# Will this change to a Trainium2 kernel pass its check?

The kernel runs 3 model parts in a row (fnetb, mingru, cerebras) on the 8 cores of one Trainium2 chip. It is written with Tile and Bass and kept as a source tree under src/, which a build step joins into one file. The check builds it, runs it in the instruction-level simulator with the race detector on, and compares the outputs with a reference. The source before the change passes.

## The change

~~~diff
--- a/src/common/core.py
+++ b/src/common/core.py
@@ -21,6 +21,7 @@
         self.listed += self.table + self.stream.landed
         self.together = [self.first, self.small, self.late, *self.table]
         self.free = {}
+        self.marks = {}
         self.evacuated = [[] for _ in range(8)]
         self.kept = 0
         self.held = {}
--- a/src/common/stream.py
+++ b/src/common/stream.py
@@ -1,6 +1,6 @@
 from src.common.arena import REGION
 from src.common.tick import Tick, wait, waits
-UNIT, UNITS, SEMS, DEPTH = 1536, REGION["ring"][1] // 1536, 24, 5
+UNIT, UNITS, SEMS, DEPTH = 1536, REGION["ring"][1] // 1536, 24, 6
 class Load:
     def __init__(self, name, source, shape, units, at):
         self.name, self.source, self.shape, self.units, self.at = name, source, shape, units, at
@@ -12,7 +12,7 @@
         self.flying = []
     def list(self, rows):
         for row in rows:
-            if len(row) == 5:
+            if len(row) != 4:
                 self.rows.append(row)
                 continue
             name, source, shape, units = row
@@ -27,7 +27,11 @@
         c = self.core
         for _ in range(min(most, len(self.rows) - self.next)):
             row = self.rows[self.next]
-            if isinstance(row, tuple):
+            if isinstance(row, tuple) and len(row) == 1:
+                if row[0] not in c.marks:
+                    return
+                wait(c.SP, *c.marks[row[0]])
+            elif isinstance(row, tuple):
                 if row[4] not in c.free:
                     return
                 self.hold()
--- a/src/plan.py
+++ b/src/plan.py
@@ -13,9 +13,11 @@
     ins, values = core.ins, core.mem["values"]
     keys = lambda first, last: cerebras.keys(ins, first, last)
     early, later = (lambda a, b: cerebras.values(ins, values, a, b, "values, first half")), (lambda a, b: cerebras.values(ins, values, a, b, "values, second half"))
-    gates = mingru.gates(ins)
-    rows = fnetb.tables(ins) + fnetb.up(ins) + keys(0, 2) + fnetb.down(ins) + keys(2, 8) + gates[:4] + early(0, 8)
-    rows += gates[4:] + mingru.sides(ins) + mingru.up(ins) + mingru.down(ins) + keys(8, 16) + later(8, 16)
-    rows += cerebras.heads(ins) + cerebras.dense(ins)
+    up, down, sides, gated, heads = fnetb.up(ins), fnetb.down(ins), mingru.sides(ins), mingru.up(ins), cerebras.heads(ins)
+    rows = fnetb.tables(ins) + up[:2] + keys(0, 2) + [("pair0",)] + up[2:] + down[:3] + [("shared0",)]
+    rows += down[3:] + keys(2, 7) + [("pair1",)] + keys(7, 8) + mingru.gates(ins) + sides[:3] + [("shared1",)]
+    rows += sides[3:] + early(0, 8) + gated[:2] + [("ends",)] + keys(8, 14) + gated[2:3] + [("pair2",)]
+    rows += gated[3:] + mingru.down(ins) + [("shared2",)] + keys(14, 16) + later(8, 16) + [("pair3",)]
+    rows += heads[:3] + [("rows",)] + heads[3:] + cerebras.dense(ins)
     core.stream.list(rows)
 
--- a/src/schedule.py
+++ b/src/schedule.py
@@ -16,19 +16,17 @@
     plan.stream(c)
     c.turned, c.keys = [], Keys(c)
     gathers = [c.nc.dram_tensor(f"gather{i}", [1024, 768], BF) for i in (0, 1)]
-    with c.section("up to attention"):
+    for e in range(4):
+        c.marks[f"pair{e}"], c.marks[f"shared{e}"] = (c.links.pair[e], 16), (c.links.shared[e], 16)
+    c.marks["ends"] = (c.links.ends, 16)
+    with c.section("all layers"):
         fnet_layer(c)
         gates_part(c, gathers[0])
         gated_part(c)
         attention(c, hand_over(c), gathers[1])
-    stores.store(c, outs[0][:, :], gathers[0][:, :])
-    stores.store(c, outs[1][:, :], gathers[1][:, :])
-    with c.section("output and mlp"):
-        last.load(c)
-        output.exchange(c, output.project(c))
-        c.stream.pump()
-        dense.down(c, dense.up(c, widen.flip(c, widen.normalize(c))))
-        last.finish(c)
+        dense_part(c)
+    for out, gathered in zip(outs, gathers):
+        stores.store(c, out[:, :], gathered[:, :])
     stores.store(c, outs[2][:, :], c.mem["all_y"][:].rearrange("p r d -> p (r d)"))
 def fnet_layer(c):
     tables.load(c)
@@ -94,19 +92,20 @@
     sided = sides.end(c, mem["xt1"], begun)
     carry.exchange(c, joined)
     c.stream.pump()
-    c.keys.flip("aaaaaaaa")
-    counts = trail.trail(c, carry.combine(c, carry.receive(c)), sided)
-    c.keys.flip("aaaa")
+    carried = carry.combine(c, carry.receive(c))
+    c.stream.pump()
+    c.keys.flip("aaaaaa")
+    counts = trail.trail(c, carried, sided)
     c.stream.pump()
     product = lambda s: out.product(c, s, "go", 6, lambda f: (c.dve, counts[s, f]), "out_bias")
     sums.send(c, 2, product(1))
     product(0)
 def gated_part(c):
     mem = c.mem
-    c.keys.flip("aaa")
+    c.keys.flip("aaaaaa")
     summed = sums.receive(c, 2)
     c.stream.pump()
-    c.keys.flip("aaaa")
+    c.keys.flip("aaaaaa")
     ready = turn_over(c, 2, summed, mingru.EPS, False, mem["xt0"], mingru.MLP_GAIN, keep=mem["keep"])
     counts = gated.up(c, mem["xt0"], ready)
     c.stream.pump()
@@ -120,6 +119,7 @@
     wait(c.POOL, c.dve, d)
     keep = c.mem["keep"]
     v = c.links.fan_out(c.links.rows, c.mem["row_in"][:], lambda r: keep[64 * (r % 2) : 64 * (r % 2) + 64, :])
+    c.marks["rows"] = (c.pool, v)
     c.sliced = c.links.fan_out(c.links.slices, c.mem["x_slice"][:], lambda r: keep[:, 192 * (r % 4) : 192 * (r % 4) + 192])
     c.holds(c.pool, *c.names("keep", "row_in", "x_slice"))
     return v
@@ -145,10 +145,10 @@
     mixed = mix.cached(c, weights.columns(c, d, a))
     preload.preload(c, F.Gelu_apprx_tanh)
     mix.exchange(c, mixed)
-    first_used_later(c)
-def first_used_later(c):
-    tensors = c.names("x_sent", "x_own", "all_x", "end_bias", "wide_rows", "h2_t", "hidden3", "partial", "parts", "y_own", "all_y")
-    c.POOL.clobber_nop([c.POOL.lower_ap(t[:]) for t in tensors])
-    c.pool.by(c.POOL.nop())
-    c.holds(c.pool, *tensors)
+def dense_part(c):
+    last.load(c)
+    output.exchange(c, output.project(c))
+    c.stream.pump()
+    dense.down(c, dense.up(c, widen.flip(c, widen.normalize(c))))
+    last.finish(c)
 
~~~

## Review

The diff reworks the load queue in src/common/stream.py: DEPTH goes from 5 to 6 and one-element mark rows now put a wait on c.SP. This look asks how the pump orders row issue, ring reuse and semaphore reuse, and what hold() does before a row.

~~~text
$ cat -n src/common/stream.py | sed -n '1,80p'
1	from src.common.arena import REGION
2	from src.common.tick import Tick, wait, waits
3	UNIT, UNITS, SEMS, DEPTH = 1536, REGION["ring"][1] // 1536, 24, 5
4	class Load:
5	    def __init__(self, name, source, shape, units, at):
6	        self.name, self.source, self.shape, self.units, self.at = name, source, shape, units, at
7	        self.tensor, self.landed, self.ready, self.freed = None, None, 0, None
8	class Stream:
9	    def __init__(self, core):
10	        self.core, self.landed = core, [Tick(core.tc, f"load{i}") for i in range(SEMS)]
11	        self.rows, self.loads, self.by_name, self.next, self.head, self.issued = [], [], {}, 0, 0, 0
12	        self.flying = []
13	    def list(self, rows):
14	        for row in rows:
15	            if len(row) == 5:
16	                self.rows.append(row)
17	                continue
18	            name, source, shape, units = row
19	            if self.head % UNITS + units > UNITS:
20	                self.head += UNITS - self.head % UNITS
21	            load = Load(name, source, shape, units, self.head)
22	            self.head += units
23	            self.rows.append(load)
24	            self.loads.append(load)
25	            self.by_name[name] = load
26	    def pump(self, most=99):
27	        c = self.core
28	        for _ in range(min(most, len(self.rows) - self.next)):
29	            row = self.rows[self.next]
30	            if isinstance(row, tuple):
31	                if row[4] not in c.free:
32	                    return
33	                self.hold()
34	                waits(c.SP, c.free[row[4]])
35	                tick = c.cached[len(self.flying) % len(c.cached)]
36	                self.flying.append((tick, tick.by(c.SP.dma_start(out=row[3], in_=row[1]), 16)))
37	                c.holds(tick, row[2])
38	            elif not self.ring_load(row):
39	                return
40	            self.next += 1
41	    def hold(self):
42	        if len(self.flying) >= DEPTH:
43	            wait(self.core.SP, *self.flying[-DEPTH])
44	    def ring_load(self, load):
45	        c, i = self.core, self.issued
46	        over = [x for x in self.loads[:i] if x.at < load.at + load.units - UNITS and x.at + x.units > load.at - UNITS]
47	        if i >= SEMS:
48	            over.append(self.loads[i - SEMS])
49	        if any(x.freed is None for x in over):
50	            return False
51	        self.hold()
52	        load.tensor = c.mem.place(load.name, "ring", load.at % UNITS * UNIT, load.shape)
53	        for x in over:
54	            wait(c.SP, c.pe, x.freed)
55	        load.landed = self.landed[i % SEMS]
56	        load.ready = load.landed.by(c.SP.dma_start(out=load.tensor[:], in_=load.source), 16)
57	        self.flying.append((load.landed, load.ready))
58	        c.holds(load.landed, load.tensor)
59	        self.issued += 1
60	        return True
61	    def use(self, name):
62	        load = self.by_name[name]
63	        assert load.tensor is not None, f"{name} has not been issued: its place is still taken"
64	        wait(self.core.PE, load.landed, load.ready)
65	        return load.tensor
66	    def free(self, *names):
67	        for name in names:
68	            load = self.by_name[name]
69	            load.freed = self.core.pe.n
70	            self.core.holds(self.core.pe, load.tensor)
~~~

stream.py:41-43 waits for the entry DEPTH back in flying, and line 35 picks a semaphore by len(flying) modulo len(c.cached), so DEPTH 6 matters if c.cached is short. Line 54 waits on freed counts. This look follows the core.py hunk: how long is c.cached, and what do holds, free and section do?

~~~text
$ cat -n src/common/core.py | sed -n '1,80p'
1	from src.common.arena import Arena
2	from src.common.columns import Columns
3	from src.common.exchange import Links
4	from src.common.stream import Stream
5	from src.common.tick import Tick
6	class Core:
7	    def __init__(self, tc, ins, outs):
8	        self.tc, self.nc, self.ins, self.outs = tc, tc.nc, ins, outs
9	        nc = tc.nc
10	        self.PE, self.ACT, self.DVE, self.POOL, self.SP = nc.tensor, nc.scalar, nc.vector, nc.gpsimd, nc.sync
11	        self.pe, self.act, self.dve, self.pool = (Tick(tc, n) for n in ("pe", "act", "dve", "pool"))
12	        self.first, self.small, self.late = (Tick(tc, n) for n in ("first", "small", "late"))
13	        self.cached = [Tick(tc, f"cached{i}") for i in range(6)]
14	        self.table = [Tick(tc, f"table{i}") for i in range(5)]
15	        self.mem = Arena(nc)
16	        self.bank = self.mem.banks
17	        self.columns = Columns(self)
18	        self.stream = Stream(self)
19	        self.links = Links(self)
20	        self.listed = [self.pe, self.act, self.dve, self.pool, self.first, self.small, self.late, *self.cached]
21	        self.listed += self.table + self.stream.landed
22	        self.together = [self.first, self.small, self.late, *self.table]
23	        self.free = {}
24	        self.evacuated = [[] for _ in range(8)]
25	        self.kept = 0
26	        self.held = {}
27	    def section(self, name):
28	        return Section(self, name)
29	    def holds(self, tick, *tensors):
30	        assert tick.n > tick.base, tick.name
31	        self.held.update({(id(t), tick.name): (tick, tick.n, t) for t in tensors})
32	    def names(self, *names):
33	        return [self.mem[n] for n in names]
34	class Section:
35	    def __init__(self, core, name):
36	        self.core, self.name = core, name
37	    def __enter__(self):
38	        c = self.core
39	        for t in c.listed:
40	            t.base, t.seen = t.n, {}
41	        self.done, c.held = {}, {}
42	        self.ctx = c.tc.tile_critical(name=self.name, done=self.done)
43	        return self.ctx.__enter__()
44	    def __exit__(self, *error):
45	        c = self.core
46	        for tick, n, t in c.held.values():
47	            n = tick.n if tick in c.together else n
48	            self.done.setdefault((tick.sem, n - tick.base), []).append(t[:])
49	        for t in c.listed:
50	            if t.n > t.base:
51	                self.done.setdefault((t.sem, t.n - t.base), [])
52	        return self.ctx.__exit__(*error)
~~~

core.py:13 gives six cached semaphores, and DEPTH 6 waits for entry i-6, the last that can share one, so that count is closed. Sections set base at entry. The marks wait on c.links.pair, shared and ends at a fixed 16: does exchange.py, imported at core.py:3, let other increments reach 16?

~~~text
$ cat -n src/common/exchange.py | sed -n '1,75p'
1	from concourse.libnrt import PhysicalAddress
2	from concourse.replica_groups import get_dma_mask_from_physical, logical_to_physical_core_id
3	from src.common.tick import Tick, wait
4	ARMS = 128
5	def route(arm, rank):
6	    there = PhysicalAddress.from_phys(logical_to_physical_core_id(arm.logical - arm.logical % 8 + rank))
7	    return dict(pid=there.pnc, routing_id=there.rid, dma_engine_mask=get_dma_mask_from_physical(arm.pa.phys, there.phys))
8	def engines(to):
9	    return bin(to["dma_engine_mask"]).count("1")
10	class Links:
11	    def __init__(self, core):
12	        tick = lambda name: Tick(core.tc, name, fresh=True)
13	        self.core = core
14	        self.sent, self.lent, self.cast, self.read = (tick(n) for n in ("sent", "lent", "cast", "read"))
15	        self.pair, self.shared = ([tick(f"{n}{e}") for e in range(4)] for n in ("pair", "shared"))
16	        self.ends, self.mix, self.x, self.parts = (tick(n) for n in ("ends_in", "mix_in", "x_in", "parts_in"))
17	        self.rows, self.slices = tick("rows_in"), tick("slices_in")
18	        self.hello = tick("hello")
19	        self.root = [tick(f"root{i}") for i in range(3)]
20	        self.reads = dict.fromkeys(range(8), 0)
21	    def to_pair(self, arrived, read, theirs, mine):
22	        c = self.core
23	        for arm in c.POOL.switch_core_id(n=ARMS):
24	            c.POOL.remote_dma(theirs, mine, arrived.sem, read.sem, **route(arm, arm.logical % 8 ^ 1))
25	        arrived.arrives(16)
26	        read.arrives(16)
27	        return c.pool.by(c.POOL.nop())
28	    def gather(self, arrived, theirs, mine):
29	        self.broadcast(arrived, theirs, mine, repeat="R p f -> S p R f")
30	    def scatter(self, arrived, theirs, mine):
31	        self.broadcast(arrived, theirs, mine, rearrange="R p (S f) -> S p R f")
32	    def broadcast(self, arrived, theirs, mine, **pattern):
33	        c, G = self.core, self.core.POOL
34	        G.remote_dma_broadcast_einops(theirs, mine, arrived.sem, self.cast.sem, **pattern)
35	        self.cast.arrives(G.remote_dma_broadcast_local_sem_inc)
36	        arrived.arrives(16)
37	        wait(G, *self.cast.now)
38	        c.pool.by(G.nop())
39	    def arms(self, send, landed=None):
40	        c, after = self.core, dict(self.reads)
41	        for arm in c.POOL.switch_core_id(n=ARMS):
42	            rank = arm.logical % 8
43	            sent = send(arm, rank)
44	            after[rank] = self.reads[rank] + sent
45	            if sent:
46	                c.POOL.wait_ge(self.read.sem, after[rank])
47	            if landed:
48	                landed(rank)
49	        self.reads = after
50	        return c.pool.by(c.POOL.nop())
51	    def transfer(self, arm, rank, arrived, theirs, mine):
52	        to = route(arm, rank)
53	        self.core.POOL.remote_dma(theirs, mine, arrived.sem, self.read.sem, **to)
54	        return engines(to)
55	    def fan_out(self, arrived, theirs, mine):
56	        G, transfer = self.core.POOL, self.transfer
57	        send = lambda arm, rank: sum(transfer(arm, r, arrived, theirs, mine(r)) for r in range(8)) if rank == 0 else 0
58	        return self.arms(send, lambda rank: G.wait_ge(arrived.sem, 16 if rank < 4 else 8))
59	    def to_root(self, i, theirs, mine):
60	        G, arrived = self.core.POOL, self.root[i]
61	        send = lambda arm, rank: self.transfer(arm, 0, arrived, theirs(rank), mine)
62	        return self.arms(send, lambda rank: G.wait_ge(arrived.sem, 96) if rank == 0 else None)
63	    def greet(self):
64	        c, t = self.core, self.core.mem["hello"]
65	        v = c.dve.by(c.DVE.memset(t[:, 0:8], 0.0))
66	        wait(c.POOL, c.dve, v)
67	        send = lambda arm, rank: self.transfer(arm, rank ^ 1, self.hello, t[:, 8:16], t[:, 0:8])
68	        self.arms(send, lambda rank: c.POOL.wait_ge(self.hello.sem, 16))
69	        c.holds(c.dve, t)
70	        c.holds(c.pool, t)
~~~

exchange.py:21-26 and 33-36 add 16 per call to an arrival semaphore, so each named tick is at 16 only if used once. This look asks, over the whole of src/, where the links, pair and shared, the pumps and the sections are used, and where Tick's wait and fresh are defined.

~~~text
$ grep -rnE 'links\.|\.pair|\.shared|stream\.pump|first_used_later|def wait|fresh|clobber|\.section\(' src
src/schedule.py:19:    with c.section("up to attention"):
src/schedule.py:26:    with c.section("output and mlp"):
src/schedule.py:29:        c.stream.pump()
src/schedule.py:37:    c.stream.pump(most=8)
src/schedule.py:41:    c.stream.pump()
src/schedule.py:44:    c.links.greet()
src/schedule.py:60:    c.stream.pump()
src/schedule.py:65:    c.stream.pump()
src/schedule.py:76:    c.stream.pump()
src/schedule.py:85:    c.links.to_root(0, lambda r: gather[128 * r : 128 * r + 128, :], mem["keep"][:])
src/schedule.py:96:    c.stream.pump()
src/schedule.py:100:    c.stream.pump()
src/schedule.py:108:    c.stream.pump()
src/schedule.py:112:    c.stream.pump()
src/schedule.py:122:    v = c.links.fan_out(c.links.rows, c.mem["row_in"][:], lambda r: keep[64 * (r % 2) : 64 * (r % 2) + 64, :])
src/schedule.py:123:    c.sliced = c.links.fan_out(c.links.slices, c.mem["x_slice"][:], lambda r: keep[:, 192 * (r % 4) : 192 * (r % 4) + 192])
src/schedule.py:129:    c.links.to_root(1, lambda r: gather[128 * r : 128 * r + 128, :], mem["keep"][:])
src/schedule.py:131:    c.stream.pump()
src/schedule.py:134:        c.stream.pump()
src/schedule.py:142:    c.stream.pump()
src/schedule.py:148:    first_used_later(c)
src/schedule.py:149:def first_used_later(c):
src/schedule.py:151:    c.POOL.clobber_nop([c.POOL.lower_ap(t[:]) for t in tensors])
src/common/sums.py:24:        wait(eng, *c.links.sent.now)
src/common/sums.py:28:    c.links.to_pair(c.links.pair[e], c.links.sent, into[:], out[:])
src/common/sums.py:32:    wait(c.PE, *c.links.pair[e].now)
src/common/sums.py:42:    c.links.to_pair(c.links.shared[e], c.links.lent, xt[:, 1], xt[:, 0])
src/common/sums.py:44:    return [ready, [c.links.shared[e].now]]
src/common/flip.py:24:        wait(eng, *c.links.lent.now)
src/common/tick.py:2:    def __init__(self, tc, name, fresh=False):
src/common/tick.py:3:        self.sem = tc.alloc_semaphore(name, fresh=fresh)
src/common/tick.py:15:def wait(eng, tick, value):
src/common/tick.py:19:def waits(eng, pairs):
src/common/exchange.py:12:        tick = lambda name: Tick(core.tc, name, fresh=True)
src/common/exchange.py:15:        self.pair, self.shared = ([tick(f"{n}{e}") for e in range(4)] for n in ("pair", "shared"))
src/mingru/carry.py:28:    c.links.gather(c.links.ends, mem["steps_t"][:], mem["step_t"][:])
src/mingru/carry.py:35:    wait(c.PE, *c.links.ends.now)
src/cerebras/mix.py:24:    waits(c.POOL, [c.links.sent.now, c.links.lent.now])
src/cerebras/mix.py:26:    c.links.gather(c.links.mix, mem["all_mix"][:], mem["mix_t"][:])
src/cerebras/widen.py:9:        wait(eng, *c.links.x.now)
(45 lines in all)
~~~

This look, from the schedule.py hunks, asks in what order loads, pumps, sends and waits are emitted around the mark rows and what the removed section boundary used to order.

~~~text
$ cat -n src/schedule.py | sed -n '12,91p'
12	F = mybir.ActivationFunctionType
13	def run(tc, ins, outs):
14	    c = Core(tc, ins, outs)
15	    plan.place(c)
16	    plan.stream(c)
17	    c.turned, c.keys = [], Keys(c)
18	    gathers = [c.nc.dram_tensor(f"gather{i}", [1024, 768], BF) for i in (0, 1)]
19	    with c.section("up to attention"):
20	        fnet_layer(c)
21	        gates_part(c, gathers[0])
22	        gated_part(c)
23	        attention(c, hand_over(c), gathers[1])
24	    stores.store(c, outs[0][:, :], gathers[0][:, :])
25	    stores.store(c, outs[1][:, :], gathers[1][:, :])
26	    with c.section("output and mlp"):
27	        last.load(c)
28	        output.exchange(c, output.project(c))
29	        c.stream.pump()
30	        dense.down(c, dense.up(c, widen.flip(c, widen.normalize(c))))
31	        last.finish(c)
32	    stores.store(c, outs[2][:, :], c.mem["all_y"][:].rearrange("p r d -> p (r d)"))
33	def fnet_layer(c):
34	    tables.load(c)
35	    consts.load(c)
36	    c.columns.load()
37	    c.stream.pump(most=8)
38	    tables.load_rows(c)
39	    biases.load(c)
40	    prepare.load(c)
41	    c.stream.pump()
42	    consts.build(c)
43	    tables.spread_rows(c)
44	    c.links.greet()
45	    preload.prepare(c)
46	    angles.turn(c, 0)
47	    angles.turn(c, 1)
48	    for k in range(8):
49	        if k + 2 < 8:
50	            angles.turn(c, k + 2)
51	        tokens.add(c, k)
52	    ready = tokens.evacuate(c)
53	    sums.send(c, 0, columns.product(c, 1, ready))
54	    columns.product(c, 0, ready)
55	    preload.preload(c, F.Gelu_apprx_tanh)
56	    c.columns.build()
57	    biases.build(c)
58	    c.keys.flip("aa")
59	    summed = sums.receive(c, 0)
60	    c.stream.pump()
61	    xt = c.mem["xt0"]
62	    c.keys.flip("aaaa")
63	    ready = turn_over(c, 0, summed, fnetb.EPS, True, xt, fnetb.GAIN, fnetb.BIAS)
64	    hid = up.up(c, xt, ready)
65	    c.stream.pump()
66	    sums.send(c, 1, down.product(c, 1, xt, hid))
67	    down.product(c, 0, xt, hid)
68	def turn_over(c, e, ready, eps, centred, xt, gain, bias=None, keep=None):
69	    pieces = norm.halves(c)
70	    v = norm.stats(c, pieces, eps, centred, ready, keep)
71	    return sums.share(c, e, xt, flip(c, xt, norm.scale(c, pieces, centred, v), gain, bias))
72	def gates_part(c, gather):
73	    mem = c.mem
74	    c.keys.flip("aaaaaa")
75	    summed = sums.receive(c, 1)
76	    c.stream.pump()
77	    v = norm.stats(c, norm.halves(c), fnetb.EPS, True, summed)
78	    kept = finish.rows(c, v)
79	    v = finish.mean_square(c, kept, mingru.EPS)
80	    pieces = [mem["keep"][:, 384 * h : 384 * h + 384] for h in (0, 1)]
81	    wait(c.ACT, c.dve, kept[1])
82	    c.keys.flip("aaaaaaaaaaaa")
83	    scaled = norm.scale(c, pieces, False, v)
84	    ready = sums.share(c, 1, mem["xt1"], flip(c, mem["xt1"], scaled, mingru.GAIN))
85	    c.links.to_root(0, lambda r: gather[128 * r : 128 * r + 128, :], mem["keep"][:])
86	    c.holds(c.pool, mem["keep"], gather)
87	    c.holds(c.dve, mem["keep"])
88	    c.holds(c.act, mem["keep"])
89	    preload.preload(c, F.Sigmoid)
90	    waits(c.PE, ready[0])
91	    begun = sides.begin(c, mem["xt1"])
~~~

schedule.py:24-31 runs last.load and output.exchange after a section boundary that the change removes; the grep shows pair, shared and ends sent from sums.py:28, sums.py:42 and carry.py:28. This look asks where pumps stand against sends and uses in the remaining layers, and which tensors first_used_later named.

~~~text
$ cat -n src/schedule.py | sed -n '91,155p'
91	    begun = sides.begin(c, mem["xt1"])
92	    waits(c.PE, ready[1])
93	    joined = carry.join(c, gates.forget_and_feed(c, mem["xt1"], lambda f: None))
94	    sided = sides.end(c, mem["xt1"], begun)
95	    carry.exchange(c, joined)
96	    c.stream.pump()
97	    c.keys.flip("aaaaaaaa")
98	    counts = trail.trail(c, carry.combine(c, carry.receive(c)), sided)
99	    c.keys.flip("aaaa")
100	    c.stream.pump()
101	    product = lambda s: out.product(c, s, "go", 6, lambda f: (c.dve, counts[s, f]), "out_bias")
102	    sums.send(c, 2, product(1))
103	    product(0)
104	def gated_part(c):
105	    mem = c.mem
106	    c.keys.flip("aaa")
107	    summed = sums.receive(c, 2)
108	    c.stream.pump()
109	    c.keys.flip("aaaa")
110	    ready = turn_over(c, 2, summed, mingru.EPS, False, mem["xt0"], mingru.MLP_GAIN, keep=mem["keep"])
111	    counts = gated.up(c, mem["xt0"], ready)
112	    c.stream.pump()
113	    product = lambda s: out.product(c, s, "md", 8, lambda f: (c.dve, counts[f // 2, s]))
114	    sums.send(c, 3, product(1))
115	    product(0)
116	def hand_over(c):
117	    summed = sums.receive(c, 3)
118	    a, d = sums.copy(c, 0, c.mem["keep"], [n for _, n in summed])
119	    wait(c.POOL, c.act, a)
120	    wait(c.POOL, c.dve, d)
121	    keep = c.mem["keep"]
122	    v = c.links.fan_out(c.links.rows, c.mem["row_in"][:], lambda r: keep[64 * (r % 2) : 64 * (r % 2) + 64, :])
123	    c.sliced = c.links.fan_out(c.links.slices, c.mem["x_slice"][:], lambda r: keep[:, 192 * (r % 4) : 192 * (r % 4) + 192])
124	    c.holds(c.pool, *c.names("keep", "row_in", "x_slice"))
125	    return v
126	def attention(c, arrived, gather):
127	    mem = c.mem
128	    prepare.build(c)
129	    c.links.to_root(1, lambda r: gather[128 * r : 128 * r + 128, :], mem["keep"][:])
130	    c.holds(c.pool, mem["keep"], gather)
131	    c.stream.pump()
132	    while c.keys.n < BANKS:
133	        c.keys.flip("ad"[c.keys.n % 2])
134	        c.stream.pump()
135	    ready = intake.flip(c, intake.normalize(c, arrived))
136	    q, k = heads.query_and_key(c, ready)
137	    v = heads.value(c)
138	    preload.preload(c, F.Exp)
139	    multiplied = scores.multiply(c, q, k)
140	    scored = scores.cached(c, c.keys, q)
141	    new = scores.new(c, multiplied)
142	    c.stream.pump()
143	    d, a, spread = weights.rows(c, scored, new)
144	    mix.new(c, spread, v)
145	    mixed = mix.cached(c, weights.columns(c, d, a))
146	    preload.preload(c, F.Gelu_apprx_tanh)
147	    mix.exchange(c, mixed)
148	    first_used_later(c)
149	def first_used_later(c):
150	    tensors = c.names("x_sent", "x_own", "all_x", "end_bias", "wide_rows", "h2_t", "hidden3", "partial", "parts", "y_own", "all_y")
151	    c.POOL.clobber_nop([c.POOL.lower_ap(t[:]) for t in tensors])
152	    c.pool.by(c.POOL.nop())
153	    c.holds(c.pool, *tensors)
~~~

schedule.py:35-91 pumps at lines 37, 41, 60, 65 and 76, with key flips between. The key flip counts are changed by the diff. This look asks which load each flip uses and frees, so that the new order of keys rows against marks can be judged.

~~~text
$ cat -n src/cerebras/keys.py | sed -n '1,60p'
1	from src.common import ring
2	from src.common.tick import wait
3	BANKS = 48
4	class Keys:
5	    def __init__(self, core):
6	        self.core, self.n = core, 0
7	    def flip(self, engines):
8	        c = self.core
9	        out = c.mem["flipped_keys"][:]
10	        for letter in engines:
11	            i, part = divmod(self.n, 3)
12	            w, at = c.stream.use(f"key{i}"), 4 + self.n % 4
13	            bank = ring.take(c, at)
14	            for q in (0, 1):
15	                for s in (0, 1):
16	                    to = bank[:, 256 * q : 256 * q + 256].rearrange("p (f s n) -> p s f n", f=2, s=2)[:, s]
17	                    lhsT = w[:, 2 * part + q, 128 * s : 128 * s + 128]
18	                    ins = c.PE.matmul(to, lhsT=lhsT, rhs=c.mem["ident"][:].rearrange("p (f n) -> p f n", f=2), start=True, stop=True)
19	            v = c.pe.by(ins)
20	            c.holds(c.pe, bank, c.mem["ident"], c.stream.by_name[f"key{i}"].tensor)
21	            if part == 2:
22	                c.stream.free(f"key{i}")
23	            eng, tick = (c.ACT, c.act) if letter == "a" else (c.DVE, c.dve)
24	            wait(eng, c.pe, v)
25	            piece = out[:, 4 * self.n : 4 * self.n + 4, :].rearrange("p f s -> p (f s)")
26	            tick.by(eng.copy(piece, bank[:]) if letter == "a" else eng.tensor_copy(piece, bank[:]))
27	            ring.done(c, at, tick)
28	            c.holds(tick, c.mem["flipped_keys"])
29	            self.n += 1
~~~

The diff moves carry.combine and carry.receive ahead of a pump and of the key flips, and the mark "ends" rests on carry.py:28 and 35. This look asks what stands before that send and what the receive reads and frees.

~~~text
$ cat -n src/mingru/carry.py | sed -n '12,70p'
12	    two = lambda ap: ap.rearrange("p (k f) -> p k f", k=2)
13	    wait(V, c.dve, v)
14	    v = c.dve.by(V.tensor_tensor(two(step[:]), two(first), second[:, 0:6].unsqueeze(1).broadcast_to([128, 2, 6]), op=A.mult))
15	    wait(V, c.dve, v)
16	    v = c.dve.by(V.tensor_tensor(step[:, 6:12], step[:, 6:12], second[:, 6:12], op=A.add))
17	    c.holds(c.dve, step, c.mem["last"])
18	    return v
19	def exchange(core, v):
20	    c, mem = core, core.mem
21	    bank = ring.take(c, 7)
22	    wait(c.PE, c.dve, v)
23	    w = c.pe.by(c.PE.transpose(bank[0:12, 0:128], mem["step"][:], mem["ident32"][:]))
24	    wait(c.DVE, c.pe, w)
25	    v = c.dve.by(c.DVE.tensor_copy(mem["step_t"][:], bank[0:12, 0:128]))
26	    ring.done(c, 7, c.dve)
27	    wait(c.POOL, c.dve, v)
28	    c.links.gather(c.links.ends, mem["steps_t"][:], mem["step_t"][:])
29	    c.holds(c.pe, *c.names("step", "ident32"), bank)
30	    c.holds(c.dve, mem["step_t"])
31	    c.holds(c.pool, mem["step_t"])
32	def receive(core):
33	    c, mem = core, core.mem
34	    bank = ring.take(c, 7)
35	    wait(c.PE, *c.links.ends.now)
36	    for r in range(8):
37	        ins = c.PE.transpose(bank[:, 12 * r : 12 * r + 12], mem["steps_t"][:, r, :], mem["ident32"][0:12, 0:12])
38	    c.holds(c.pe, mem["steps_t"], mem["ident32"], bank)
39	    return c.pe.by(ins)
40	def combine(core, received):
41	    c, V, out = core, core.DVE, core.mem["carries"]
42	    steps = c.bank[7][:, 0:96].rearrange("p (r k) -> p r k", r=8)
43	    both = lambda g, at: steps[:, 2 * g : 2 * g + 2, at : at + 6]
44	    slot = lambda g: out[:, g, :].rearrange("p (h c) -> p h c", h=2)
45	    pid = V.partition_id()
46	    V.memset(out[:, 0, :], 0.0)
47	    wait(V, c.pe, received)
48	    v = c.dve.by(V.tensor_copy(slot(1), both(0, 6)))
49	    for g in (1, 2):
50	        wait(V, c.dve, v)
51	        v = c.dve.by(V.tensor_tensor(slot(g + 1), slot(g), both(g, 0), op=A.mult))
52	        wait(V, c.dve, v)
53	        v = c.dve.by(V.tensor_tensor(slot(g + 1), slot(g + 1), both(g, 6), op=A.add))
54	    ring.done(c, 7, c.dve)
55	    wait(V, c.dve, v)
56	    entering = out[:].rearrange("p g c -> p (g c)")[:, bass.ds(pid * 6, 6)]
57	    first, second = in_order(c, c.mem["carry"], 6)
58	    ends, _ = in_order(c, c.mem["last"], 12)
59	    V.tensor_copy(first, entering)
60	    v = c.dve.by(V.tensor_tensor(second, entering, ends[:, 0:6], op=A.mult))
61	    wait(V, c.dve, v)
62	    v = c.dve.by(V.tensor_tensor(second, second, ends[:, 6:12], op=A.add))
63	    c.holds(c.dve, out, *c.names("carry", "last"))
64	    return v
~~~

carry.py:28 sends the ends and 35 waits before PE reaches the key8 flip, so that side orders ends; keys.py:12 uses key n//3 and 22 frees it at its third part. Open: bytes of the tensors named at schedule.py:150 once the section boundary is gone. This look asks where they are placed and what else is issued on SP.

~~~text
$ grep -rnE 'x_sent|x_own|all_x|end_bias|wide_rows|h2_t|hidden3|"partial|"parts|y_own|all_y|SP\.|\.SP\b|REGION =' src
src/schedule.py:32:    stores.store(c, outs[2][:, :], c.mem["all_y"][:].rearrange("p r d -> p (r d)"))
src/schedule.py:150:    tensors = c.names("x_sent", "x_own", "all_x", "end_bias", "wide_rows", "h2_t", "hidden3", "partial", "parts", "y_own", "all_y")
src/common/arena.py:3:REGION = {"const": (0, 7168), "keys": (7168, 49152), "values": (56320, 49152), "ring": (105472, 67584), "act": (173056, 39744)}
src/common/core.py:10:        self.PE, self.ACT, self.DVE, self.POOL, self.SP = nc.tensor, nc.scalar, nc.vector, nc.gpsimd, nc.sync
src/common/stream.py:34:                waits(c.SP, c.free[row[4]])
src/common/stream.py:36:                self.flying.append((tick, tick.by(c.SP.dma_start(out=row[3], in_=row[1]), 16)))
src/common/stream.py:43:            wait(self.core.SP, *self.flying[-DEPTH])
src/common/stream.py:54:            wait(c.SP, c.pe, x.freed)
src/common/stream.py:56:        load.ready = load.landed.by(c.SP.dma_start(out=load.tensor[:], in_=load.source), 16)
src/common/exchange.py:16:        self.ends, self.mix, self.x, self.parts = (tick(n) for n in ("ends_in", "mix_in", "x_in", "parts_in"))
src/fnetb/tables.py:6:    pid = c.SP.partition_id()
src/fnetb/tables.py:14:                c.table[2 * i].by(c.SP.dma_start(out=mem[name][:, slot, at], in_=source), 16)
src/fnetb/tables.py:16:        c.table[2 * i + 1].by(c.SP.dma_start(out=mem["x_cols"][:, k, :], in_=x[:, k, bass.ds(half * 384, 384)]), 16)
src/fnetb/tables.py:18:    c.table[4].by(c.SP.dma_start(out=mem["x_rows"][:], in_=ins["fnetb_x"][bass.ds(pid * 128, 128), :]), 16)
src/cerebras/widen.py:7:    c, mem, x, rows = core, core.mem, core.mem["all_x"], core.mem["wide_rows"]
src/cerebras/widen.py:27:            ins = c.PE.matmul(c.bank[j][:, 128 * i : 128 * i + 128], lhsT=mem["wide_rows"][:, at : at + 128], rhs=mem["ident"][:], start=True, stop=True)
src/cerebras/widen.py:34:            ins = gained(c, j >= 2, mem["h2_t"][:, k, :], c.bank[j][:, 128 * i : 128 * i + 128], c.columns.col(MLP_GAIN, k), c.columns.col(MLP_BIAS, k))
src/cerebras/widen.py:36:        c.holds(tick, mem["h2_t"], mem["cols"], c.bank[j])
src/cerebras/widen.py:37:    c.holds(c.pe, *c.names("wide_rows", "ident"), *c.bank[0:4])
src/cerebras/plan.py:7:    "raw_in": ("act", 39616, (64, 12), F32), "all_mix": ("act", 25728, (128, 8, 192), BF), "parts": ("act", 25728, (128, 8, 192), BF),
src/cerebras/plan.py:8:    "all_x": ("act", 6144, (128, 8, 102), F32), "x_sent": ("act", 29600, (128, 102), F32), "h_t": ("act", 3072, (128, 12, 64), BF), "q_t": ("act", 4608, (128, 192), BF),
src/cerebras/plan.py:12:    "x_own": ("act", 28800, (128, 192), F32), "end_bias": ("act", 30368, (1, 192), BF),
src/cerebras/plan.py:13:    "x_slice": ("act", 30752, (128, 192), BF), "peak": ("act", 31136, (64, 16), F32), "y_own": ("act", 31200, (128, 192), BF),
src/cerebras/plan.py:14:    "wide_rows": ("act", 31584, (128, 1536), BF), "h2_t": ("act", 0, (128, 12, 128), BF), "hidden3": ("act", 3072, (128, 6, 128), BF),
src/cerebras/plan.py:15:    "partial": ("act", 34656, (128, 1536), BF), "all_y": ("act", 0, (128, 8, 192), BF),
src/cerebras/dense.py:16:                ins = c.PE.matmul(bank[:, 128 * f : 128 * f + 128], lhsT=lhsT, rhs=mem["h2_t"][:, k, :], start=k == 0, stop=k == 11)
src/cerebras/dense.py:20:            ins = c.ACT.activation(mem["hidden3"][:, i, :], bank[:, 128 * f : 128 * f + 128], GELU, bias=c.columns.col(UP_BIAS, i), scale=1.0)
src/cerebras/dense.py:24:    c.holds(c.pe, mem["h2_t"], *c.bank[4:7])
src/cerebras/dense.py:25:    c.holds(c.act, mem["hidden3"], mem["cols"])
src/cerebras/dense.py:31:        c.bank[q][:, 0:384], lhsT=mem["hidden3"][:, f, :], rhs=w[f][:, 384 * q : 384 * q + 384], start=f == 0, stop=f == 5, skip_group_check=True
src/cerebras/dense.py:43:        out = mem["partial"][:, 384 * q : 384 * q + 384]
src/cerebras/dense.py:45:        c.holds(tick, mem["partial"], c.bank[q])
src/cerebras/dense.py:47:    c.holds(c.pe, mem["hidden3"], *c.bank[0:4])
src/cerebras/finish.py:6:    consts.put(core, core.late, core.ACT, [("end_bias", consts.row(core, "cerebras_b_down"))])
src/cerebras/finish.py:9:    c.links.scatter(c.links.parts, mem["parts"][:], mem["partial"][:])
src/cerebras/finish.py:11:    c.PE.matmul(out, lhsT=mem["ones"][:], rhs=mem["end_bias"][:], start=True, stop=False)
src/cerebras/finish.py:14:        ins = c.PE.matmul(out, lhsT=mem["ident"][:], rhs=mem["parts"][:, r, :], start=False, stop=r == 7)
src/cerebras/finish.py:16:    v = c.dve.by(c.DVE.tensor_tensor(mem["y_own"][:], out, mem["x_own"][:], op=A.add))
src/cerebras/finish.py:18:    c.links.to_root(2, lambda r: mem["all_y"][:, r, :], mem["y_own"][:])
src/cerebras/finish.py:19:    c.holds(c.pe, *c.names("parts", "ident", "ones", "end_bias"), c.bank[4])
(49 lines in all)
~~~

cerebras/plan.py:7-15 places end_bias at act 30368 and finish.py:6 loads it on ACT; its neighbours are still open. First the moved carry.combine: it reads bank 7 through c.bank, and key flips at keys.py:12-13 take banks 4 to 7. This look asks what ring.take and ring.done make PE wait for.

~~~text
$ cat -n src/common/ring.py | sed -n '1,20p'
1	from src.common.tick import waits
2	def take(core, i):
3	    waits(core.PE, core.evacuated[i])
4	    return core.bank[i]
5	def done(core, i, tick):
6	    core.evacuated[i] = [tick.now]
7	    core.holds(tick, core.bank[i])
~~~

Still open are the bytes of end_bias, all_x, x_own, wide_rows, h2_t and partial, all named at schedule.py:150, now that the boundary after attention is gone. This look asks which other act tenants in cerebras/plan.py share them.

~~~text
$ cat -n src/cerebras/plan.py | sed -n '1,60p'
1	from src.common.arena import BF, F32
2	TENSORS = {
3	    "v_bias": ("const", 5440, (1, 384), BF), "o_bias": ("const", 6208, (1, 192), BF), "ones32": ("const", 6592, (128, 1), F32),
4	    "parity": ("const", 6624, (128, 192), BF),
5	    "flipped_keys": ("keys", 0, (128, 192, 128), BF), "values": ("values", 0, (128, 96, 256), BF),
6	    "row_in": ("act", 16896, (64, 768), BF), "rows_in": ("act", 23040, (64, 768), BF), "stat_in": ("act", 39584, (64, 8), F32),
7	    "raw_in": ("act", 39616, (64, 12), F32), "all_mix": ("act", 25728, (128, 8, 192), BF), "parts": ("act", 25728, (128, 8, 192), BF),
8	    "all_x": ("act", 6144, (128, 8, 102), F32), "x_sent": ("act", 29600, (128, 102), F32), "h_t": ("act", 3072, (128, 12, 64), BF), "q_t": ("act", 4608, (128, 192), BF),
9	    "k_t": ("act", 4992, (128, 192), BF), "qk": ("act", 5376, (128, 192), F32), "new_v": ("act", 24576, (64, 384), BF),
10	    "spread": ("act", 25344, (64, 3, 64), BF), "scores": ("act", 0, (128, 192), F32), "weights": ("act", 768, (64, 384), F32),
11	    "twice": ("act", 23040, (64, 3, 2, 128), BF), "weights_t": ("act", 37728, (128, 2, 192), BF), "mix_t": ("act", 38496, (128, 192), BF),
12	    "x_own": ("act", 28800, (128, 192), F32), "end_bias": ("act", 30368, (1, 192), BF),
13	    "x_slice": ("act", 30752, (128, 192), BF), "peak": ("act", 31136, (64, 16), F32), "y_own": ("act", 31200, (128, 192), BF),
14	    "wide_rows": ("act", 31584, (128, 1536), BF), "h2_t": ("act", 0, (128, 12, 128), BF), "hidden3": ("act", 3072, (128, 6, 128), BF),
15	    "partial": ("act", 34656, (128, 1536), BF), "all_y": ("act", 0, (128, 8, 192), BF),
16	}
17	def two_by_two(source):
18	    return source.rearrange("b h s e -> (b h s e)").rearrange("(q p x) -> p q x", p=128, x=256)
19	def keys(ins, first, last):
20	    source = two_by_two(ins["cerebras_k_past"])
21	    return [(f"key{i}", source[:, 6 * i : 6 * i + 6, :], (128, 6, 256), 2) for i in range(first, last)]
22	def values(ins, tensor, first, last, key):
23	    source = two_by_two(ins["cerebras_v_past"])
24	    return [(f"value{i}", source[:, 6 * i : 6 * i + 6, :], tensor, tensor[:, 6 * i : 6 * i + 6, :], key) for i in range(first, last)]
25	def heads(ins):
26	    fours = lambda name: ins[name].rearrange("(k c p) d -> k p c d", p=128, c=4)
27	    return [(f"c{n}{k}", fours(f"cerebras_w_{n}")[k], (128, 4, 384), 2) for n in "qkv" for k in range(3)]
28	def dense(ins):
29	    up = ins["cerebras_w_up"].rearrange("(k c p) d -> k p c d", p=128, c=2)
30	    down = ins["cerebras_w_down"].rearrange("(k p) d -> k p d", p=128)
31	    rows = [("co", ins["cerebras_w_o"].rearrange("(c p) d -> p c d", p=128), (128, 12, 192), 3)]
32	    return rows + [(f"cu{k}", up[k], (128, 2, 768), 2) for k in range(6)] + [(f"cd{k}", down[k], (128, 1536), 2) for k in range(6)]
~~~

ring.py:2-7 makes PE wait for the latest evacuation, and carry.py:54 registers it after the last bank 7 read, so bank 7 is closed. Still open: ring room and rows before each mark. Which rows, units and frees exist, from plan listings and every stream.use, stream.free and free entry in src/?

~~~text
$ grep -rnE 'return .*\[\(f?"|^    rows \+?= .*\(|for (k|i|n|j|f) in range\([0-9, ]+\)\]|stream\.(use|free)|\.free\[|\.late,' src
src/common/arena.py:9:        self.banks = [nc.alloc_psum_tensor(f"bank{i}", [128, 512], F32) for i in range(8)]
src/common/core.py:13:        self.cached = [Tick(tc, f"cached{i}") for i in range(6)]
src/common/core.py:14:        self.table = [Tick(tc, f"table{i}") for i in range(5)]
src/common/core.py:20:        self.listed = [self.pe, self.act, self.dve, self.pool, self.first, self.small, self.late, *self.cached]
src/common/core.py:22:        self.together = [self.first, self.small, self.late, *self.table]
src/common/stream.py:34:                waits(c.SP, c.free[row[4]])
src/common/exchange.py:19:        self.root = [tick(f"root{i}") for i in range(3)]
src/fnetb/down.py:4:    w = [c.stream.use(f"fdown{k}") for k in range(6)]
src/fnetb/down.py:20:        c.stream.free(*(f"fdown{k}" for k in range(6)))
src/fnetb/tokens.py:29:    c.free["values, first half"] = [c.pe.now]
src/fnetb/tables.py:21:    rows = (("gain_row", "fnetb_g_b0"), ("bias_row", "fnetb_b_b0"), ("down_bias", "fnetb_b_m0down"))
src/fnetb/tables.py:23:        consts.put(core, core.first if i < 2 else core.late, core.ACT, [(name, consts.row(core, source))])
src/fnetb/plan.py:11:    return [(f"{t}_d", ins[f"fnetb_{t}_d"].rearrange("(c p) d -> p c d", p=128), (128, 3, 768), 3) for t in ("cos", "sin")]
src/fnetb/plan.py:14:    return [(f"fup{k}", w[128 * k : 128 * k + 128, :], (128, 1536), 2) for k in range(6)]
src/fnetb/plan.py:17:    return [(f"fdown{k}", w[k], (128, 2, 768), 2) for k in range(6)]
src/fnetb/columns.py:5:    w = [c.stream.use("cos_d"), c.stream.use("sin_d")]
src/fnetb/columns.py:17:        c.stream.free("cos_d", "sin_d")
src/fnetb/up.py:14:    w = [c.stream.use(f"fup{k}") for k in range(6)]
src/fnetb/up.py:33:    c.stream.free(*(f"fup{k}" for k in range(6)))
src/plan.py:17:    rows = fnetb.tables(ins) + fnetb.up(ins) + keys(0, 2) + fnetb.down(ins) + keys(2, 8) + gates[:4] + early(0, 8)
src/plan.py:18:    rows += gates[4:] + mingru.sides(ins) + mingru.up(ins) + mingru.down(ins) + keys(8, 16) + later(8, 16)
src/plan.py:19:    rows += cerebras.heads(ins) + cerebras.dense(ins)
src/mingru/gates.py:13:        c.stream.use(f"gf{k}")
src/mingru/gates.py:14:        c.stream.use(f"gu{k}")
src/mingru/gates.py:32:    c.stream.free(*(f"g{n}{k}" for n in "fu" for k in range(3)))
src/mingru/trail.py:17:    c.free["values, second half"] = [c.dve.now]
src/mingru/sides.py:10:        c.stream.use(f"gy{k}")
src/mingru/sides.py:25:    c.stream.free(*(f"gy{k}" for k in range(3)))
src/mingru/biases.py:7:    consts.put(core, core.late, core.ACT, [("out_bias", consts.row(core, "mingru_b_o"))])
src/mingru/plan.py:16:    return [(f"g{n}{k}", w[n][k], (128, 2, 768), 2) for k in range(3) for n in "fu"]
src/mingru/plan.py:18:    return [(f"g{n}{k}", pairs(ins, f"mingru_w_{n}")[k], (128, 2, 768), 2) for n in "yo" for k in range(3)]
src/mingru/plan.py:21:    return [(f"{n}{k}", w[n][k], (128, 3, 1024), 4) for k in range(2) for n in ("mg", "mu")]
src/mingru/plan.py:23:    return [(f"md{k}", pairs(ins, "mingru_w_mdown")[k], (128, 2, 768), 2) for k in range(4)]
src/mingru/up.py:19:    w = {n: [c.stream.use(f"{n}{k}") for k in range(2)] for n in ("mg", "mu")}
src/mingru/up.py:39:    c.stream.free(*(f"{n}{k}" for n in ("mg", "mu") for k in range(2)))
src/mingru/out.py:4:    w = [c.stream.use(f"{name}{k}") for k in range(chunks // 2)]
src/mingru/out.py:15:        c.stream.free(*(f"{name}{k}" for k in range(chunks // 2)))
src/cerebras/plan.py:21:    return [(f"key{i}", source[:, 6 * i : 6 * i + 6, :], (128, 6, 256), 2) for i in range(first, last)]
src/cerebras/plan.py:24:    return [(f"value{i}", source[:, 6 * i : 6 * i + 6, :], tensor, tensor[:, 6 * i : 6 * i + 6, :], key) for i in range(first, last)]
src/cerebras/plan.py:27:    return [(f"c{n}{k}", fours(f"cerebras_w_{n}")[k], (128, 4, 384), 2) for n in "qkv" for k in range(3)]
(56 lines in all)
~~~

The ring of 67584/1536 = 44 units admits each key before its flip. The frees of both value halves are at tokens.py:29 and trail.py:17. Not opened: cerebras/mix.py beyond two lines, cerebras/out.py, dense.py's waits, and the fnetb and mingru tile addresses. Does the changed kernel pass the check?

## Verdict

1. DEPTH becomes 6, SP waits on arrival marks, rows and flips move, and two sections become one.
2. Semaphores: core.py:13 has six cached ticks, and stream.py:43 waits for the entry six back, so reuse stays ordered. Exchange.py:25 and 36 add 16 to each arrival.
3. Mark order: key0 and key1 precede pair0. Flips 6-11 need key2 and key3, before pair1; 12-23 need up to key7, before shared1. Flips 24-29 follow carry.py:35 on PE. Keys up to 13 precede pair2, covering flips to 41; the md rows precede shared2. No PE wait for these arrivals needs a load behind its own mark.
4. Ring: key8 lies at 78-80, over key2 at 34-36, freed at flip 8; key13 at 88-90 lies over key7 at 44-46, freed at flip 23. The pump at schedule.py:96 can issue key13. Key15 at 108-110 waits for go0 at 64-66.
5. Bank 7: carry.py:54 records the last read before the final copies, and ring.py:3 makes PE wait.
6. Removed boundary, the heaviest risk: parts shares all_mix, h2_t shares scores, and all_y shares h2_t. The mix, x and parts exchanges likely order these and the banks; cerebras/out.py and most of mix.py were not read, and older act tenants under end_bias were not seen. This stays open, weighed as likely safe.
7. The SP load at tables.py:18 likely precedes the first pump, as it uses pid from line 6.

Forecast: passes.

## The check

~~~text
tile_stack_fnetb_mingru_cerebras.py: 52 modules, 1641 lines
Relative error of output 0 in the simulator: 3.646e-03
Relative error of output 1 in the simulator: 6.318e-03
Relative error of output 2 in the simulator: 7.433e-03
1 passed
~~~

## What the pass rests on

The changed kernel passed with output errors 3.646e-03, 6.318e-03 and 7.433e-03, which does not show why. The choice taken is the place of the shared1 mark behind key7. Schedule.py:82 flips key4 to key7 before line 84 sends the shared1 half. Does the check deadlock when the mark stands ahead of key7?

The row order in src/plan.py keeps key7 ahead of the shared1 mark in the SP queue. The flips at schedule.py:82 make PE wait for key7, and line 84 puts the flip of xt1 behind them on PE before sums.py:42 sends that half to the other core. With the mark ahead of key7, SP waits for the other core's send, that send waits for its PE, and its PE waits for its own key7 load behind SP's wait. Both cores of a pair should stay in that cycle.

~~~diff
--- a/src/plan.py
+++ b/src/plan.py
@@ -15,7 +15,7 @@
     early, later = (lambda a, b: cerebras.values(ins, values, a, b, "values, first half")), (lambda a, b: cerebras.values(ins, values, a, b, "values, second half"))
     up, down, sides, gated, heads = fnetb.up(ins), fnetb.down(ins), mingru.sides(ins), mingru.up(ins), cerebras.heads(ins)
     rows = fnetb.tables(ins) + up[:2] + keys(0, 2) + [("pair0",)] + up[2:] + down[:3] + [("shared0",)]
-    rows += down[3:] + keys(2, 7) + [("pair1",)] + keys(7, 8) + mingru.gates(ins) + sides[:3] + [("shared1",)]
+    rows += down[3:] + keys(2, 7) + [("pair1",), ("shared1",)] + keys(7, 8) + mingru.gates(ins) + sides[:3]
     rows += sides[3:] + early(0, 8) + gated[:2] + [("ends",)] + keys(8, 14) + gated[2:3] + [("pair2",)]
     rows += gated[3:] + mingru.down(ins) + [("shared2",)] + keys(14, 16) + later(8, 16) + [("pair3",)]
     rows += heads[:3] + [("rows",)] + heads[3:] + cerebras.dense(ins)
~~~

A deadlock: most likely the build succeeds and the simulator stops with semaphores named, SP waiting for shared1 and PE waiting for the arrival of key7; no race and no wrong values.

~~~text
tile_stack_fnetb_mingru_cerebras.py: 52 modules, 1641 lines
E   concourse.bass_interp.DeadlockException: Deadlock detected!
Core 1 deadlocked waiting for Sem103 (dve), sem=46 is_ge 47 in I-2322
Core 1 deadlocked waiting for Sem152 (shared1), sem=0 is_ge 16 in I-8477
Core 1 deadlocked waiting for Sem101 (pe), sem=57 is_ge 61 in I-2312
Core 1 deadlocked waiting for Sem140 (load21), sem=0 is_ge 16 in I-2278
Core 1 deadlocked waiting for Sem101 (pe), sem=57 is_ge 58 in I-2284
(cores stuck: [0, 1, 2, 3, 4, 5, 6, 7]; every core's waits and its program are in check.log)
1 failed
~~~

## Why

In src/plan.py the passing change lists key7 ahead of the shared1 mark, where SP waits for shared1 to reach 16. On PE the flips at src/schedule.py:82, which use key4 to key7, come before the flip of xt1 at line 84, whose result is then sent to the paired core and raises its shared1. With key7, the gates rows and the first three sides rows behind the mark, all eight cores were stuck; core 1 showed shared1 at 0 of 16 and load21, the semaphore of key7's load, at 0 of 16. The runs do not isolate the other marks, DEPTH 6, the moved flips or the joined sections. In both passing versions no SP wait for shared1 stood ahead of key7's load; the version that put one there deadlocked.

Read before the verdict: src/common/stream.py:1-80, src/common/core.py:1-80, src/common/exchange.py:1-75, src/schedule.py:12-91, src/schedule.py:91-155, src/cerebras/keys.py:1-60, src/mingru/carry.py:12-70, src/common/ring.py:1-20, src/cerebras/plan.py:1-60.
